# Will this change to a Trainium2 kernel pass its check?

The kernel runs 3 model parts in a row (gte, moonl, ernie) on the 8 cores of one Trainium2 chip. It is written with Tile and Bass and kept as a source tree under src/, which a build step joins into one file. The check builds it, runs it in the instruction-level simulator with the race detector on, and compares the outputs with a reference. The source before the change passes.

## The change

~~~diff
--- a/src/common/consts.py
+++ b/src/common/consts.py
@@ -9,7 +9,7 @@
 PLAN = stack(
     CONST, CONST_END,
     ("id_f", (P, P), F32), ("id", (P, P), BF), ("ones", (P, P), BF), ("mask_f", (P, P), F32), ("mask", (P, P), BF), ("swap_f", (P, P), F32),
-    ("b_rows", (2, 256), BF), ("qkb", (P, 4), F32), ("pick", (P, 2), F32), ("par_rows", (NROWS, P), BF), ("par", (P, NROWS), F32), ("ecs_rows", (1, 128), BF), ("ecs_rep", (1, 2, 64, 2), BF), ("ecs", (P, 2), F32), ("eps", (P, 2), F32), ("zero", (P, 256), BF),
+    ("b_rows", (2, 256), BF), ("qkb", (P, 4), F32), ("pick", (P, 2), F32), ("par_rows", (NROWS, P), BF), ("par", (P, NROWS), F32), ("ecs_rows", (1, 128), BF), ("ecs_rep", (1, 2, 64, 2), BF), ("ecs", (P, 2), F32), ("eps", (P, 2), F32), ("zero", (P, 16), BF), ("hello", (16, 8, 16), BF),
 )
 def tables(nc):
     r, i = np.divmod(np.arange(P), 16)
--- a/src/common/exchange.py
+++ b/src/common/exchange.py
@@ -6,6 +6,9 @@
 GOT = 16
 def to_all(k, dst, src, arrived, kind, pattern, **sizes):
     k.nc.gpsimd.remote_dma_broadcast_einops(dst, src, remote_sem=arrived, local_sem=k.s.sent, sizes=sizes or None, **{kind: pattern})
+def hello(k):
+    k.nc.gpsimd.wait_ge(k.s.ones, 2)
+    to_all(k, k.c.hello[:], k.c.zero[0:16, 0:16], k.s.hi, "repeat", "R p f -> S p R f")
 def to_partner(k, dst, src, arrived):
     for arm in k.nc.gpsimd.switch_core_id(n=ARMS):
         peer = get_hbm_peer(arm.pa)
--- a/src/common/sems.py
+++ b/src/common/sems.py
@@ -7,9 +7,9 @@
     "nz", "ns", "nc", "nq", "ng", "nl", "nr", "nt", "no",
     "mtd", "op", "gt", "up", "ga", "hd", "dn", "pt", "su",
     "rod", "rop", "mt8", "mtp", "mtc", "lt", "la", "lx", "lz", "ltt", "rk", "rq", "qx", "lp", "kn", "ke", "qo", "ko", "rx", "y1", "y3",
-    "kp", "kev_a", "kev_d", "eq", "er", "erp", "es", "em", "emp", "ew", "ev", "en", "eo", "ex", "eg", "eh", "ed", "ef", "ey",
+    "kp", "kev_a", "kev_d", "eq", "er", "erp", "es", "em", "emp", "ew", "ev", "en", "eo", "er2", "er3", "ex", "eg", "eh", "ed", "ef", "ey",
     "rwp", "rw",
-    "xa", "xx1", "xp1", "l0", "xk", "xl", "xn", "xr", "xm", "xx2", "xp2", "l1", "xy", "xo", "xh", "x2A", "xf", "sent",
+    "hi", "xa", "xx1", "xp1", "l0", "xk", "xl", "xn", "xr", "xm", "xx2", "xp2", "l1", "xy", "xo", "xh", "x2A", "xf", "sent",
     "done0", "done1", "done2",
 )
 def make(tc):
--- /dev/null
+++ b/src/common/warm.py
@@ -0,0 +1,5 @@
+from src.common.isa import spread
+def keep(k, n, bank):
+    for _ in range(n):
+        k.nc.tensor.matmul(k.bank.f32(bank, 512).rearrange("p (x n) -> p x n", x=4), k.c.ones[:], spread(k.c.ones[:], 1, 4), start=True, stop=True)
+
--- a/src/ernie/keys.py
+++ b/src/ernie/keys.py
@@ -16,7 +16,7 @@
     s = k.s
     engine, copy, sem = (k.nc.scalar, k.nc.scalar.copy, s.kev_a) if g % 2 else (k.nc.vector, k.nc.vector.tensor_copy, s.kev_d)
     if g < 2:
-        engine.wait_ge(s.sent, 10 * SENT)
+        engine.wait_ge(s.sent, 11 * SENT)
     engine.wait_ge(s.kp, g + 1)
     first = GROUPS[g][0]
     copy(k.e.kT[:, first : first + len(GROUPS[g])].rearrange("p t n -> p (t n)"), bank(k, g)).then_inc(sem, 1)
--- a/src/ernie/mlp.py
+++ b/src/ernie/mlp.py
@@ -1,19 +1,18 @@
 from src.common import exchange, norms
-from src.common.exchange import FIRST_GOT, GOT
+from src.common.exchange import FIRST_GOT
 from src.common.isa import ACT, ALU
 from src.common.stream import landed
 from src.ernie.config import FT
 def pe(k):
     pe, e, s = k.nc.tensor, k.e, k.s
-    h = e.h2A[:].rearrange("p r (t i) -> p t r i", t=8)
     for name in ("ewg", "ewu", "ewd"):
         landed(k, pe, name)
-    pe.wait_ge(s.xh, GOT)
+    pe.wait_ge(s.er3, 2)
     for w, bank in ((e.ewg, 4), (e.ewu, 5)):
-        out = k.bank.f32(bank, 72).rearrange("p (f r i) -> p f r i", f=FT, r=8)
+        out = k.bank.f32(bank, 72).rearrange("p (f n) -> p f n", f=FT)
         for f in range(FT):
             for t in range(8):
-                last = pe.matmul(out[:, f], w[:, t, f * 128 : f * 128 + 128], h[:, t], start=t == 0, stop=t == 7)
+                last = pe.matmul(out[:, f], w[:, t, f * 128 : f * 128 + 128], e.h2A[:, t, :], start=t == 0, stop=t == 7)
         last.then_inc(s.eg, 1)
     pe.wait_ge(s.eh, 2)
     y = k.bank.f32(6, 192).rearrange("p (t n) -> p t n", t=8)
--- a/src/ernie/oproj.py
+++ b/src/ernie/oproj.py
@@ -18,6 +18,14 @@
     for t in range(8):
         last = pe.matmul(k.bank.f32(3, 3), k.c.ones[:], e.esq2[:, t, :], start=t == 0, stop=t == 7)
     last.then_inc(s.ns, 1)
+    pe.wait_ge(s.no, 7)
+    for t in range(8):
+        last = pe.transpose(k.bank.bf(4, 1024, rows=(0, 3))[:, t * 128 : t * 128 + 128], e.eh2[:, t, :], k.c.id[:])
+    last.then_inc(s.er2, 1)
+    pe.wait_ge(s.xh, GOT)
+    for t in range(8):
+        last = pe.transpose(k.bank.bf(5, 192)[:, 24 * t : 24 * t + 24], e.h2R[:, t * 128 : t * 128 + 128], k.c.id[:24, :24])
+    last.then_inc(s.er2, 1)
 def act(k):
     act, e, s = k.nc.scalar, k.e, k.s
     act.wait_ge(s.ex, 3)
@@ -38,12 +46,16 @@
     dve.wait_ge(s.ng, 6)
     dve.wait_ge(s.nr, 6)
     dve.tensor_tensor(e.eh2[:], e.exg2[:], spread(e.ers2[:], 1, 8), op=ALU.mult).then_inc(s.no, 1)
+    dve.wait_ge(s.er2, 1)
+    dve.tensor_copy(e.hrow[:], k.bank.bf(4, 1024, rows=(0, 3))).then_inc(s.er3, 1)
+    dve.wait_ge(s.er2, 2)
+    dve.tensor_copy(e.h2A[:].rearrange("p t n -> p (t n)"), k.bank.bf(5, 192)).then_inc(s.er3, 1)
 def pool(k):
     pool, e, s = k.nc.gpsimd, k.e, k.s
     flat = lambda t: t[:].rearrange("p t n -> p (t n)")
     pool.wait_ge(s.ex, 1)
     exchange.to_partner(k, e.xoR[:], e.xoS[:], s.xo)
-    pool.wait_ge(s.no, 7)
-    exchange.to_all(k, e.h2A[:], flat(e.eh2), s.xh, "repeat", "R p f -> S p R f")
+    pool.wait_ge(s.er3, 1)
+    exchange.to_all(k, e.h2R[:], e.hrow[:], s.xh, "repeat", "R i n -> S (R i) n")
     exchange.to_first(k, [e.x2A[:, r, :] for r in range(8)], flat(e.ex2), s.x2A)
 
--- a/src/ernie/plan.py
+++ b/src/ernie/plan.py
@@ -2,7 +2,7 @@
 from src.common.isa import BF, F32, P
 from src.moonl import plan as moonl
 LATER = moonl.KEEP["latA"][0]
-KEEP = {**stack(LATER, LATER + 2 * KB, ("h2A", (P, 8, 24), BF), ("x2A", (P, 8, 24), F32)), **stack(LATER + 2 * KB, LATER + 5 * KB, ("parts", (P, 8, 192), BF))}
+KEEP = {**stack(LATER, LATER + 2 * KB, ("h2R", (24, 1024), BF)), **stack(LATER + 2 * KB, LATER + 5 * KB, ("parts", (P, 8, 192), BF)), **stack(LATER + 5 * KB, LATER + 6 * KB, ("x2A", (P, 8, 24), F32))}
 CACHE = stack(W3, END, ("kc", (P, 6, 11, 128), BF), ("vc", (P, 6, 11, 128), BF))
 TURNED = stack(moonl.ACT_END, ACTS_END, ("kT", (P, 66, 128), BF))
 PROJ = {**stack(W1, W1 + 16 * KB, ("ewq", (P, 8, 1024), BF)), **stack(W1 + 38 * KB, W3, ("ewk", (P, 8, 128), BF), ("ewv", (P, 8, 128), BF))}
@@ -12,9 +12,9 @@
     ("x6", (P, 2, 8, 3), BF), ("xoR", (P, 8, 3), F32), ("pad", (P, 928), BF),
     ("esq", (P, 2, 8, 3), BF), ("exg", (P, 2, 8, 3), F32), ("ers", (P, 6), F32), ("eh6", (P, 2, 8, 3), BF), ("qk", (P, 10, 6), F32), ("et", (P, 9, 6), F32), ("eq6", (P, 9, 6), BF),
     ("m1", (P, 48), F32), ("m2", (P, 48), F32), ("m3", (48, 1), F32), ("dg", (48, 48), BF), ("pT", (P, 11, 48), BF), ("pn", (P, 48), F32), ("pvn", (P, 48), F32), ("tot", (P, 48), F32),
-    ("emix", (P, 48), BF), ("xoS", (P, 8, 3), F32), ("ex2", (P, 8, 3), F32), ("esq2", (P, 8, 3), BF), ("exg2", (P, 8, 3), F32), ("ers2", (P, 3), F32), ("eh2", (P, 8, 3), BF),
+    ("emix", (P, 48), BF), ("xoS", (P, 8, 3), F32), ("ex2", (P, 8, 3), F32), ("esq2", (P, 8, 3), BF), ("exg2", (P, 8, 3), F32), ("ers2", (P, 3), F32), ("eh2", (P, 8, 3), BF), ("h2A", (P, 8, 24), BF),
     ("eact", (P, 72), F32), ("ehid", (P, 3, 24), BF), ("epart", (P, 192), BF), ("yT", (P, 8, 24), BF),
 )
-ROWS = stack(moonl.ACT["mhid"][0], moonl.ACT["mpart"][0], ("erows", (24, 1024), BF))
+ROWS = {**stack(moonl.ACT["mhid"][0], moonl.ACT["mpart"][0], ("erows", (24, 1024), BF)), **stack(moonl.ACT["mact"][0] + 2 * KB, moonl.ACT["mhid"][0], ("hrow", (3, 1024), BF))}
 PLAN = {**KEEP, **CACHE, **TURNED, **PROJ, **MLP, **ACTS, **ROWS}
 
--- a/src/gte/attn.py
+++ b/src/gte/attn.py
@@ -1,5 +1,6 @@
 from types import SimpleNamespace
 from src.common import attention, exchange
+from src.common.exchange import GOT
 from src.gte.config import SCALE, TILES
 def describe(k):
     nc, g = k.nc, k.g
@@ -39,6 +40,7 @@
     k.nc.tensor.wait_ge(k.s.ones, 2)
     attention.pe(k, a)
 def pool(k):
+    k.nc.gpsimd.wait_ge(k.s.hi, GOT)
     k.nc.gpsimd.wait_ge(k.s.nm, 3)
     exchange.to_all(k, k.g.recv[:], k.g.mix[:], k.s.xa, "rearrange", "R (S j) x n -> S (x j) R n", j=8)
 
--- a/src/gte/qkv.py
+++ b/src/gte/qkv.py
@@ -20,6 +20,7 @@
         elif b == 1:
             pe.wait_ge(s.xt_a, 2)
             pe.wait_ge(s.xt_d, 3)
+            pe.wait_ge(s.tab, 2)
         else:
             pe.wait_ge(s.wh, 8)
         cols = bass.ds(mine * 320, 320) if b == 2 else slice(320 * b, 320 * b + 320)
@@ -30,7 +31,6 @@
             last.then_inc(s.qk, 1)
     landed(k, pe, "wv")
     landed(k, pe, "bv")
-    pe.wait_ge(s.tab, 2)
     for i, (_, tiles) in enumerate(VBANKS):
         if i == 2:
             pe.wait_ge(s.raw, 1)
--- a/src/gte/turn.py
+++ b/src/gte/turn.py
@@ -1,6 +1,8 @@
 from src.common.isa import ALU, spread
 from src.common.stream import landed
+from src.common import warm
 from src.gte.loads import ORDER
+WARM = (2, 2, 2, 2, 4)
 def place(engine_copy, dst, src, tile):
     for part in range(2):
         col = (128 * tile - 128 + 64 * part) % 640
@@ -8,9 +10,9 @@
         last = engine_copy(out, src[:, :, 64 * part : 64 * part + 64].rearrange("p t (j r) -> p t r j", r=8))
     return last
 def x_bank(k, n):
-    return k.bank.bf(n % 2, 768).rearrange("p (t n) -> p t n", t=6)
+    return k.bank.all[:, 1024 * (n % 2) : 1024 * (n % 2) + 1024].rearrange("p (b n) -> p b n", b=2)[:, :, 0:384].rearrange("p b (t n) -> p b t n", t=3)
 def table_bank(k, j):
-    return k.bank.bf(2 + j, 640)
+    return k.bank.bf(6 + j, 640)
 def pe(k):
     pe, g, s = k.nc.tensor, k.g, k.s
     pe.wait_ge(s.boot, 17)
@@ -19,8 +21,9 @@
         if n >= 2:
             pe.wait_ge(s.xt_a if n % 2 else s.xt_d, n // 2)
         for t in range(6):
-            last = pe.transpose(x_bank(k, n)[:, t, :], g.x[:, tile, t::6], k.c.id[:])
+            last = pe.matmul(x_bank(k, n)[:, t // 3, t % 3, :], g.x[:, tile, t::6], k.c.id[:], start=True, stop=True)
         last.then_inc(s.xp, 1)
+        warm.keep(k, WARM[n], 5)
     pe.wait_ge(s.par_in, 64)
     for part in range(2):
         last = pe.transpose(k.bank.bf(4, 2, at=2 * part), k.c.b_rows[:, 128 * part : 128 * part + 128], k.c.id[:2, :2])
@@ -39,7 +42,9 @@
     last.then_inc(s.own, 1)
 def evacuate(k, engine_copy, engine, n, sem):
     engine.wait_ge(k.s.xp, n + 1)
-    place(engine_copy, k.g.xT[:], x_bank(k, n), ORDER[n]).then_inc(sem, 1)
+    for b in range(2):
+        last = place(engine_copy, k.g.xT[:, 3 * b : 3 * b + 3], x_bank(k, n)[:, b], ORDER[n])
+    last.then_inc(sem, 1)
 def table(k, engine_copy, engine, j, dst):
     engine.wait_ge(k.s.csp, j + 2)
     for tile in range(5):
--- a/src/moonl/attn.py
+++ b/src/moonl/attn.py
@@ -41,7 +41,7 @@
     attention.pe(k, a)
 def pool(k):
     m = k.m
-    k.nc.gpsimd.wait_ge(k.s.sent, 8 * SENT)
+    k.nc.gpsimd.wait_ge(k.s.sent, 9 * SENT)
     k.nc.gpsimd.wait_ge(k.s.nm, 5)
     exchange.to_all(k, m.mixR[:], m.mix[:], k.s.xm, "rearrange", "R (S i) b n -> S (b i) R n", i=16)
 
--- a/src/moonl/proj.py
+++ b/src/moonl/proj.py
@@ -65,7 +65,7 @@
     rotate(dve, s.rq, 0, (m.qr[:, 0], m.qr[:, 1]), halves[:, :, 0], halves[:, :, 1], cos, sin, [m.mt[:, j] for j in range(4)])
 def pool(k):
     pool, m, s = k.nc.gpsimd, k.m, k.s
-    pool.wait_ge(s.sent, 3 * SENT)
+    pool.wait_ge(s.sent, 4 * SENT)
     pool.wait_ge(s.lx, 1)
     exchange.to_all(k, m.krA[64:96], m.krT[64:96, :], s.xk, "repeat", "R p f -> S p R f")
     pool.wait_ge(s.lz, 1)
--- a/src/schedule.py
+++ b/src/schedule.py
@@ -1,5 +1,6 @@
 from types import SimpleNamespace
 from src.common import arena, attention, consts, params, sems, stream
+from src.common import exchange, warm
 from src.common.exchange import FIRST_GOT, SENT
 from src.ernie import attn as e_attn
 from src.ernie import keys as e_keys
@@ -56,12 +57,13 @@
     consts.pool_loads(k)
     g_turn.pool(k)
     g_qkv.pool(k)
+    exchange.hello(k)
     attention.pool(k, k.ga)
     g_attn.pool(k)
     g_oproj.pool(k)
-    m_inp.pool(k)
     for t in range(8):
         m_reorder.pool(k, t)
+    m_inp.pool(k)
     g_mlp.pool(k)
     m_proj.pool(k)
     m_lift.pool(k)
@@ -74,9 +76,11 @@
     e_oproj.pool(k)
     m_rows.pool(k)
     e_mlp.pool(k)
-    nc.gpsimd.wait_ge(s.sent, 17 * SENT)
+    nc.gpsimd.wait_ge(s.sent, 18 * SENT)
 def pe(k):
     k.pid_pe = k.nc.tensor.partition_id()
+    k.nc.tensor.wait_ge(k.s.ones, 1)
+    warm.keep(k, 4, 7)
     g_turn.pe(k)
     g_qkv.pe(k)
     g_attn.pe(k, k.ga)
~~~

## Review

The diff shrinks the constant zero from 256 to 16 columns and adds a hello tile in src/common/consts.py. Where are zero and ones written, which semaphore counts does ones get, and where in memory does the constant stack lie?

~~~text
$ cat -n src/common/consts.py | sed -n '1,75p'
1	import numpy as np
2	from src.common.arena import CONST, CONST_END, stack
3	from src.common.isa import BF, F32, P
4	BIG = -float(2**100)
5	ROWS = {"gte_g_a": (0, 6), "gte_b_a": (6, 6), "gte_g_m": (12, 6), "gte_b_m": (18, 6), "moonl_g_a": (24, 8), "moonl_g_m": (32, 8),
6	        "moonl_g_c": (40, 2), "ernie_g_a": (42, 8), "ernie_g_m": (50, 8)}
7	NROWS = 58
8	PARAMS = 13
9	PLAN = stack(
10	    CONST, CONST_END,
11	    ("id_f", (P, P), F32), ("id", (P, P), BF), ("ones", (P, P), BF), ("mask_f", (P, P), F32), ("mask", (P, P), BF), ("swap_f", (P, P), F32),
12	    ("b_rows", (2, 256), BF), ("qkb", (P, 4), F32), ("pick", (P, 2), F32), ("par_rows", (NROWS, P), BF), ("par", (P, NROWS), F32), ("ecs_rows", (1, 128), BF), ("ecs_rep", (1, 2, 64, 2), BF), ("ecs", (P, 2), F32), ("eps", (P, 2), F32), ("zero", (P, 256), BF),
13	)
14	def tables(nc):
15	    r, i = np.divmod(np.arange(P), 16)
16	    token = 8 * i + r
17	    mask = np.where(token[:, None] >= token[None, :], 0.0, BIG).astype(np.float32)
18	    swap = np.zeros((P, P), np.float32)
19	    even = np.arange(0, P, 2)
20	    swap[even + 1, even] = -1.0
21	    swap[even, even + 1] = 1.0
22	    return {"id_f": nc.inline_tensor(np.eye(P, dtype=np.float32), "id_tab"), "mask_f": nc.inline_tensor(mask, "mask_tab"),
23	            "swap_f": nc.inline_tensor(swap, "swap_tab")}
24	def col(k, name):
25	    row, n = ROWS[name]
26	    return k.c.par[:, row : row + n]
27	def act_loads(k):
28	    nc, c, ins, s = k.nc, k.c, k.ins, k.s
29	    nc.scalar.dma_start(c.id_f[:], k.tables["id_f"][:, :]).then_inc(s.boot, 16)
30	    nc.scalar.wait_ge(s.ones, 1)
31	    for j, n in enumerate("qk"):
32	        rows = c.b_rows[j : j + 1, :].rearrange("o (b x h d) -> o b x h d", b=2, x=2, h=2)
33	        bias = ins[f"gte_b_{n}"][:].unsqueeze(0).rearrange("o (h x d) -> o x h d", h=3, x=2)
34	        nc.scalar.dma_start(rows[:, 0], bias[:, :, 0:2]).then_inc(s.par_in, 16)
35	        nc.scalar.dma_start(rows[:, 1, :, 0], bias[:, :, 2]).then_inc(s.par_in, 16)
36	def pool_loads(k):
37	    c, ins, s = k.c, k.ins, k.s
38	    moves = [(c.par_rows[row : row + n, :], ins[name][:].rearrange("(t p) -> t p", p=P)) for name, (row, n) in ROWS.items()]
39	    moves += [(c.ecs_rows[:, 64 * j : 64 * j + 64], ins[f"ernie_{n}"][:, :]) for j, n in enumerate(("cos", "sin"))]
40	    moves += [(getattr(c, n)[:], k.tables[n][:, :]) for n in ("mask_f", "swap_f")]
41	    for dst, src in moves:
42	        k.nc.gpsimd.dma_start(dst, src).then_inc(s.prm, 16)
43	    assert len(moves) == PARAMS
44	def pool(k):
45	    nc, c, s = k.nc, k.c, k.s
46	    nc.gpsimd.memset(c.b_rows[:], 0.0)
47	    nc.gpsimd.memset(c.zero[:], 0.0)
48	    nc.gpsimd.memset(c.eps[:, 0:1], 1e-5)
49	    nc.gpsimd.memset(c.eps[:, 1:2], 1e-6)
50	    nc.gpsimd.memset(c.ones[:], 1.0).then_inc(s.ones, 1)
~~~

Lines 44-50 of src/common/consts.py answer half: Pool clears zero, fills ones and adds 1 to s.ones, so the second count comes from elsewhere and the stack start is not shown. Which lines increment s.ones, who reads zero, and who uses s.tab, s.boot and s.csp?

~~~text
$ grep -rnE 's\.ones|c\.zero|\.zero\b|s\.tab\b|s\.csp|s\.boot|s\.own\b|s\.qk\b|s\.wh\b|s\.raw\b|s\.xt_[ad]' src
src/gte/turn.py:16:    pe.wait_ge(s.boot, 17)
src/gte/turn.py:20:            pe.wait_ge(s.xt_a if n % 2 else s.xt_d, n // 2)
src/gte/turn.py:27:    last.then_inc(s.csp, 1)
src/gte/turn.py:32:        last.then_inc(s.csp, 1)
src/gte/turn.py:39:    last.then_inc(s.own, 1)
src/gte/turn.py:44:    engine.wait_ge(k.s.csp, j + 2)
src/gte/turn.py:47:    last.then_inc(k.s.tab, 1)
src/gte/turn.py:50:    nc.vector.wait_ge(s.boot, 16)
src/gte/turn.py:51:    nc.vector.tensor_copy(c.id[:], c.id_f[:]).then_inc(s.boot, 1)
src/gte/turn.py:56:        evacuate(k, nc.vector.tensor_copy, nc.vector, n, s.xt_d)
src/gte/turn.py:57:    nc.vector.wait_ge(s.csp, 1)
src/gte/turn.py:59:    evacuate(k, nc.vector.tensor_copy, nc.vector, 4, s.xt_d)
src/gte/turn.py:64:        evacuate(k, nc.scalar.copy, nc.scalar, n, s.xt_a)
src/gte/turn.py:67:    k.nc.scalar.wait_ge(k.s.own, 1)
src/gte/turn.py:68:    k.nc.scalar.copy(k.g.xoT[:].rearrange("p t n -> p (t n)"), k.bank.bf(1, 480)).then_inc(k.s.own, 1)
src/gte/attn.py:39:    k.nc.tensor.wait_ge(k.s.ones, 2)
src/gte/qkv.py:16:            pe.wait_ge(s.xt_d, 2)
src/gte/qkv.py:17:            pe.wait_ge(s.xt_a, 1)
src/gte/qkv.py:18:            pe.wait_ge(s.wh, 4)
src/gte/qkv.py:21:            pe.wait_ge(s.xt_a, 2)
src/gte/qkv.py:22:            pe.wait_ge(s.xt_d, 3)
src/gte/qkv.py:24:            pe.wait_ge(s.wh, 8)
src/gte/qkv.py:30:            last.then_inc(s.qk, 1)
src/gte/qkv.py:33:    pe.wait_ge(s.tab, 2)
src/gte/qkv.py:36:            pe.wait_ge(s.raw, 1)
src/gte/qkv.py:47:            act.wait_ge(s.qk, 2 * b + part + 1)
src/gte/qkv.py:49:            act.activation(g.raw[:, b, part, :], block_bank(k, b, part), ACT.Identity, bias=k.c.qkb[:, j : j + 1]).then_inc(s.raw, 1)
src/gte/qkv.py:50:    act.wait_ge(s.ones, 2)
src/gte/qkv.py:58:    dve.wait_ge(s.raw, 2 * b + 2)
src/gte/qkv.py:67:    dve.wait_ge(s.tab, 2)
src/gte/qkv.py:82:            pool.tensor_copy(rows[:, :, 0, x], cols[:, :, 0:2, x]).then_inc(s.wh, 1)
src/gte/qkv.py:83:            pool.tensor_copy(rows[:, :, 1, x, 0], cols[:, :, 2, x]).then_inc(s.wh, 1)
src/gte/qkv.py:84:    pool.memset(g.v[:, :, :, 64:65], 1.0).then_inc(s.ones, 1)
src/gte/oproj.py:37:    dve.wait_ge(s.own, 2)
src/ernie/mlp.py:41:    k.nc.gpsimd.memset(k.e.x2A[:, 1:8, :], 0.0).then_inc(k.s.ones, 1)
src/ernie/mlp.py:42:    k.nc.gpsimd.memset(k.e.parts[:, 1:8, :], 0.0).then_inc(k.s.ones, 1)
src/ernie/mlp.py:43:    k.nc.gpsimd.wait_ge(k.s.ones, 5)
src/moonl/proj.py:26:    last.then_inc(s.qk, 1)
src/moonl/proj.py:38:    last.then_inc(s.qk, 1)
src/moonl/proj.py:49:    act.wait_ge(s.qk, 8)
(49 lines in all)
~~~

src/gte/qkv.py:84 supplies the second count of s.ones on Pool, behind src/common/consts.py:50, and no reader of zero was in the part shown. In src/gte/qkv.py, which banks do the blocks use beside the new table banks 6 and 7 and the waits of lines 16 to 36?

~~~text
$ cat -n src/gte/qkv.py | sed -n '1,80p'
1	from concourse import bass
2	from src.common.isa import ACT, ALU, spread
3	from src.common.stream import landed
4	BANKS = ((4, 5), (6, 7), (0, 1))
5	VBANKS = ((2, (0, 1)), (3, (2, 3)), (4, (4,)))
6	def block_bank(k, b, part):
7	    return k.bank.f32(BANKS[b][part], 320)
8	def v_bank(k, i):
9	    bank, tiles = VBANKS[i]
10	    return k.bank.f32(bank, 192 * len(tiles)).rearrange("p (t n) -> p t n", n=192)
11	def pe(k):
12	    pe, g, s = k.nc.tensor, k.g, k.s
13	    mine = k.pid_pe % 2
14	    for b in range(3):
15	        if b == 0:
16	            pe.wait_ge(s.xt_d, 2)
17	            pe.wait_ge(s.xt_a, 1)
18	            pe.wait_ge(s.wh, 4)
19	            pe.wait_ge(s.par, 1)
20	        elif b == 1:
21	            pe.wait_ge(s.xt_a, 2)
22	            pe.wait_ge(s.xt_d, 3)
23	        else:
24	            pe.wait_ge(s.wh, 8)
25	        cols = bass.ds(mine * 320, 320) if b == 2 else slice(320 * b, 320 * b + 320)
26	        w = g.wqh if b == 2 else g.wkh
27	        for part in range(2):
28	            for t in range(6):
29	                last = pe.matmul(block_bank(k, b, part), w[:, t, part, :], g.xT[:, t, cols], start=t == 0, stop=t == 5)
30	            last.then_inc(s.qk, 1)
31	    landed(k, pe, "wv")
32	    landed(k, pe, "bv")
33	    pe.wait_ge(s.tab, 2)
34	    for i, (_, tiles) in enumerate(VBANKS):
35	        if i == 2:
36	            pe.wait_ge(s.raw, 1)
37	        for j, tile in enumerate(tiles):
38	            pe.matmul(v_bank(k, i)[:, j], k.c.ones[0:1, :], g.bv[:], start=True, stop=False)
39	            for t in range(6):
40	                last = pe.matmul(v_bank(k, i)[:, j], g.xT[:, t, tile * 128 : tile * 128 + 128], g.wv[:, t, :], start=False, stop=t == 5)
41	        last.then_inc(s.vp, 1)
42	def act(k):
43	    act, g, s = k.nc.scalar, k.g, k.s
44	    act.wait_ge(s.par, 1)
45	    for b in range(3):
46	        for part in range(2):
47	            act.wait_ge(s.qk, 2 * b + part + 1)
48	            j = 2 * part + (b < 2)
49	            act.activation(g.raw[:, b, part, :], block_bank(k, b, part), ACT.Identity, bias=k.c.qkb[:, j : j + 1]).then_inc(s.raw, 1)
50	    act.wait_ge(s.ones, 2)
51	    for i, (_, tiles) in enumerate(VBANKS):
52	        act.wait_ge(s.vp, i + 1)
53	        act.copy(g.v[:, tiles[0] : tiles[-1] + 1, :, 0:64], v_bank(k, i).rearrange("p t (h d) -> p t h d", h=3)).then_inc(s.vv, 1)
54	def rotate(k, b, out, cols):
55	    dve, g, s = k.nc.vector, k.g, k.s
56	    both = lambda ap: spread(ap, 1, 2)
57	    dve.wait_ge(s.rp, 4 * b)
58	    dve.wait_ge(s.raw, 2 * b + 2)
59	    x = g.raw[:, b]
60	    dve.tensor_tensor(g.t[:, 1][0:64], x[64:128], both(g.sinT[64:128, cols]), op=ALU.mult).then_inc(s.rp, 1)
61	    dve.tensor_tensor(g.t[:, 1][64:128], x[0:64], both(g.sinT[0:64, cols]), op=ALU.mult).then_inc(s.rp, 1)
62	    dve.tensor_tensor(g.t[:, 0], x, both(g.cosT[:, cols]), op=ALU.mult).then_inc(s.rp, 1)
63	    dve.wait_ge(s.rp, 4 * b + 3)
64	    dve.tensor_tensor(out, g.t[:, 0], g.t[:, 1], op=ALU.add).then_inc(s.rp, 1)
65	def dve(k):
66	    dve, g, s = k.nc.vector, k.g, k.s
67	    dve.wait_ge(s.tab, 2)
68	    for b in range(2):
69	        cols = slice(320 * b, 320 * b + 320)
70	        rotate(k, b, g.kk[:, :, cols], cols)
71	    rotate(k, 2, g.q[:], bass.ds(k.pid_dve % 2 * 320, 320))
72	    dve.wait_ge(s.rp, 12)
73	    for j, (out, cols) in enumerate(((slice(0, 320), slice(0, 320)), (slice(320, 384), slice(256, 320)), (slice(384, 640), slice(0, 256)))):
74	        dve.tensor_scalar(g.qm[:, out], g.q[:, 0, cols], k.c.pick[:, min(j, 1) : min(j, 1) + 1], None, op0=ALU.mult).then_inc(s.rp, 1)
75	def pool(k):
76	    pool, g, s = k.nc.gpsimd, k.g, k.s
77	    for dst, src, name in ((g.wkh, g.wk, "wk"), (g.wqh, g.wq, "wq")):
78	        rows = dst[:].rearrange("p t b (x h d) -> p t b x h d", x=2, h=2)
79	        cols = src[:].rearrange("p t (h x d) -> p t h x d", h=3, x=2)
80	        landed(k, pool, name)
~~~

The grep placed the s.csp steps in src/gte/turn.py, and the s.own steps there and in src/gte/oproj.py:37. Which banks and waits do the x, parameter, table and own steps of that file have?

~~~text
$ cat -n src/gte/turn.py | sed -n '1,68p'
1	from src.common.isa import ALU, spread
2	from src.common.stream import landed
3	from src.gte.loads import ORDER
4	def place(engine_copy, dst, src, tile):
5	    for part in range(2):
6	        col = (128 * tile - 128 + 64 * part) % 640
7	        out = dst[:, :, col : col + 64].rearrange("p t (r j) -> p t r j", r=8)
8	        last = engine_copy(out, src[:, :, 64 * part : 64 * part + 64].rearrange("p t (j r) -> p t r j", r=8))
9	    return last
10	def x_bank(k, n):
11	    return k.bank.bf(n % 2, 768).rearrange("p (t n) -> p t n", t=6)
12	def table_bank(k, j):
13	    return k.bank.bf(2 + j, 640)
14	def pe(k):
15	    pe, g, s = k.nc.tensor, k.g, k.s
16	    pe.wait_ge(s.boot, 17)
17	    for n, tile in enumerate(ORDER):
18	        landed(k, pe, f"x{tile}")
19	        if n >= 2:
20	            pe.wait_ge(s.xt_a if n % 2 else s.xt_d, n // 2)
21	        for t in range(6):
22	            last = pe.transpose(x_bank(k, n)[:, t, :], g.x[:, tile, t::6], k.c.id[:])
23	        last.then_inc(s.xp, 1)
24	    pe.wait_ge(s.par_in, 64)
25	    for part in range(2):
26	        last = pe.transpose(k.bank.bf(4, 2, at=2 * part), k.c.b_rows[:, 128 * part : 128 * part + 128], k.c.id[:2, :2])
27	    last.then_inc(s.csp, 1)
28	    pe.wait_ge(s.cs4, 3)
29	    for j in range(2):
30	        for tile in range(5):
31	            last = pe.transpose(table_bank(k, j)[:, 128 * tile : 128 * tile + 128], g.cs4[:, tile, j, :], k.c.id[:])
32	        last.then_inc(s.csp, 1)
33	def pe_own(k):
34	    pe, g, s = k.nc.tensor, k.g, k.s
35	    landed(k, pe, "xo")
36	    pe.wait_ge(s.dg, 8)
37	    for t in range(6):
38	        last = pe.transpose(k.bank.bf(1, 480)[:, 80 * t : 80 * t + 80], g.xo[:, t * 128 : t * 128 + 128], k.c.id[:80, :80])
39	    last.then_inc(s.own, 1)
40	def evacuate(k, engine_copy, engine, n, sem):
41	    engine.wait_ge(k.s.xp, n + 1)
42	    place(engine_copy, k.g.xT[:], x_bank(k, n), ORDER[n]).then_inc(sem, 1)
43	def table(k, engine_copy, engine, j, dst):
44	    engine.wait_ge(k.s.csp, j + 2)
45	    for tile in range(5):
46	        last = place(engine_copy, dst[:].unsqueeze(1), table_bank(k, j)[:, 128 * tile : 128 * tile + 128].unsqueeze(1), tile)
47	    last.then_inc(k.s.tab, 1)
48	def dve(k):
49	    nc, c, s = k.nc, k.c, k.s
50	    nc.vector.wait_ge(s.boot, 16)
51	    nc.vector.tensor_copy(c.id[:], c.id_f[:]).then_inc(s.boot, 1)
52	    for j in range(2):
53	        for q in range(4):
54	            nc.vector.memset(c.pick[32 * q : 32 * q + 32, j : j + 1], float(q % 2 == j))
55	    for n in (0, 2):
56	        evacuate(k, nc.vector.tensor_copy, nc.vector, n, s.xt_d)
57	    nc.vector.wait_ge(s.csp, 1)
58	    nc.vector.tensor_copy(c.qkb[:], k.bank.bf(4, 4)).then_inc(s.par, 1)
59	    evacuate(k, nc.vector.tensor_copy, nc.vector, 4, s.xt_d)
60	    table(k, nc.vector.tensor_copy, nc.vector, 0, k.g.cosT)
61	def act(k):
62	    nc, s = k.nc, k.s
63	    for n in (1, 3):
64	        evacuate(k, nc.scalar.copy, nc.scalar, n, s.xt_a)
65	    table(k, nc.scalar.copy, nc.scalar, 1, k.g.sinT)
66	def act_own(k):
67	    k.nc.scalar.wait_ge(k.s.own, 1)
68	    k.nc.scalar.copy(k.g.xoT[:].rearrange("p t n -> p (t n)"), k.bank.bf(1, 480)).then_inc(k.s.own, 1)
~~~

The diff and the files show tables now in banks 6 and 7, block 1 held by s.tab 2 (moved by the diff to just after the waits of qkv.py:21-22), v banks 2 and 3 behind s.xt_a 2, and block 2 behind s.xt_d 3. The diff raises four s.sent waits: which waits, exchange calls and zero readers exist in src/, and in what order do they run?

~~~text
$ grep -rnE 'sent\b|SENT|to_all\(|to_partner\(|to_first\(|remote_dma|switch_core_id|\bzero\b' src
src/gte/mlp.py:48:    exchange.to_partner(k, g.psum[:], g.part[:], s.xp1)
src/gte/attn.py:43:    exchange.to_all(k, k.g.recv[:], k.g.mix[:], k.s.xa, "rearrange", "R (S j) x n -> S (x j) R n", j=8)
src/gte/rows.py:16:    exchange.to_first(k, [k.g.land0[:, r, :] for r in range(8)], k.g.rows[:], k.s.l0)
src/gte/oproj.py:45:    exchange.to_partner(k, g.x1T[:, 1], g.x1T[:, 0], s.xx1)
src/ernie/mlp.py:47:    exchange.to_first(k, [e.parts[:, r, :] for r in range(8)], e.epart[:], s.xf)
src/ernie/oproj.py:45:    exchange.to_partner(k, e.xoR[:], e.xoS[:], s.xo)
src/ernie/oproj.py:47:    exchange.to_all(k, e.h2A[:], flat(e.eh2), s.xh, "repeat", "R p f -> S p R f")
src/ernie/oproj.py:48:    exchange.to_first(k, [e.x2A[:, r, :] for r in range(8)], flat(e.ex2), s.x2A)
src/ernie/keys.py:1:from src.common.exchange import SENT
src/ernie/keys.py:19:        engine.wait_ge(s.sent, 10 * SENT)
src/moonl/proj.py:3:from src.common.exchange import SENT
src/moonl/proj.py:68:    pool.wait_ge(s.sent, 3 * SENT)
src/moonl/proj.py:70:    exchange.to_all(k, m.krA[64:96], m.krT[64:96, :], s.xk, "repeat", "R p f -> S p R f")
src/moonl/proj.py:72:    exchange.to_all(k, m.latA[:].rearrange("p r t n -> p r (t n)"), m.latT[:].rearrange("p t n -> p (t n)"), s.xl, "repeat", "R p f -> S p R f")
src/moonl/proj.py:74:    exchange.to_all(k, m.qA[0:64], m.qn[:], s.xn, "rearrange", "R (h d) S n -> S d R (h n)", h=2)
src/moonl/proj.py:76:    exchange.to_all(k, m.qA[64:96], m.qr[:].rearrange("p x h n -> p x (h n)"), s.xr, "rearrange", "R (S d) x c -> S (x d) R c", d=16)
src/moonl/mlp.py:42:    exchange.to_partner(k, k.m.mrecv[:], k.m.mpart[:], k.s.xp2)
src/moonl/mlp.py:44:    exchange.to_partner(k, k.e.x6[:, 1], k.e.x6[:, 0], k.s.xy)
src/moonl/attn.py:3:from src.common.exchange import SENT
src/moonl/attn.py:44:    k.nc.gpsimd.wait_ge(k.s.sent, 8 * SENT)
src/moonl/attn.py:46:    exchange.to_all(k, m.mixR[:], m.mix[:], k.s.xm, "rearrange", "R (S i) b n -> S (b i) R n", i=16)
src/moonl/rows.py:16:    exchange.to_first(k, [k.m.land1[:, r, :] for r in range(8)], k.m.mrows[:], k.s.l1)
src/moonl/oproj.py:41:    exchange.to_partner(k, k.m.h2[:, 1], k.m.h2[:, 0], k.s.xx2)
src/schedule.py:3:from src.common.exchange import FIRST_GOT, SENT
src/schedule.py:77:    nc.gpsimd.wait_ge(s.sent, 17 * SENT)
src/common/consts.py:12:    ("b_rows", (2, 256), BF), ("qkb", (P, 4), F32), ("pick", (P, 2), F32), ("par_rows", (NROWS, P), BF), ("par", (P, NROWS), F32), ("ecs_rows", (1, 128), BF), ("ecs_rep", (1, 2, 64, 2), BF), ("ecs", (P, 2), F32), ("eps", (P, 2), F32), ("zero", (P, 256), BF),
src/common/consts.py:47:    nc.gpsimd.memset(c.zero[:], 0.0)
src/common/exchange.py:3:SENT = 16
src/common/exchange.py:7:def to_all(k, dst, src, arrived, kind, pattern, **sizes):
src/common/exchange.py:8:    k.nc.gpsimd.remote_dma_broadcast_einops(dst, src, remote_sem=arrived, local_sem=k.s.sent, sizes=sizes or None, **{kind: pattern})
src/common/exchange.py:9:def to_partner(k, dst, src, arrived):
src/common/exchange.py:10:    for arm in k.nc.gpsimd.switch_core_id(n=ARMS):
src/common/exchange.py:12:        k.nc.gpsimd.remote_dma(dst, src, remote_sem=arrived, local_sem=k.s.sent, pid=peer.peer_pid, routing_id=peer.peer_routing_id,
src/common/exchange.py:14:def route_to_first(arm):
src/common/exchange.py:17:def to_first(k, slots, src, arrived):
src/common/exchange.py:18:    for arm in k.nc.gpsimd.switch_core_id(n=ARMS):
src/common/exchange.py:21:            first, mask = route_to_first(arm)
src/common/exchange.py:23:            k.nc.gpsimd.remote_dma(slots[r], src, remote_sem=arrived, local_sem=k.s.sent, pid=first.pnc, routing_id=first.rid, dma_engine_mask=mask)
src/common/exchange.py:25:        if r == 0 or FIRST_BITS[r] < SENT:
src/common/exchange.py:26:            k.nc.gpsimd.sem_inc(k.s.sent, SENT - FIRST_BITS.get(r, 0))
(41 lines in all)
~~~

The diff puts hello on Pool and swaps m_inp.pool with m_reorder.pool in src/schedule.py: what stands ahead and behind on Pool there?

~~~text
$ cat -n src/schedule.py | sed -n '24,100p'
24	from src.moonl import oproj as m_oproj
25	from src.moonl import plan as m_plan
26	from src.moonl import proj as m_proj
27	from src.moonl import reorder as m_reorder
28	from src.moonl import rows as m_rows
29	def loads(k):
30	    s, gate = k.s, stream.gate
31	    items = g_loads.own(k) + m_loads.queries(k)
32	    items += [gate(s.nm, 3)] + g_loads.up_w(k)
33	    items += [gate(s.no, 1)] + g_loads.down_w(k) + m_loads.latent(k) + m_loads.out_w(k)[:4]
34	    items += [gate(s.pt, 1), gate(s.up, 4)] + m_loads.out_w(k)[4:] + m_loads.gate_w(k)
35	    items += [gate(s.rq, 6), gate(s.qx, 1)] + m_loads.up_w(k)[:5]
36	    items += [gate(s.nm, 5)] + m_loads.up_w(k)[5:]
37	    items += [gate(s.no, 5)] + m_loads.down_w(k) + e_loads.keys(k)
38	    items += [gate(s.pt, 2)] + e_loads.proj(k) + e_loads.values(k) + e_loads.out_w(k) + e_loads.mlp_w(k)
39	    return items
40	def sp(k):
41	    nc, s = k.nc, k.s
42	    first = g_loads.inputs(k) + g_loads.out_w(k) + g_loads.gate_w(k)
43	    stream.issue(k, first, window=sems.RING)
44	    k.pid = nc.sync.partition_id()
45	    rest = loads(k)
46	    k.at = stream.places(first + rest)
47	    stream.issue(k, rest, len(first))
48	    for arrived, n, done in ((s.l0, 2, s.done0), (s.l1, 4, s.done1)):
49	        nc.sync.wait_ge(s.rw, n)
50	        nc.sync.wait_ge(arrived, FIRST_GOT)
51	        nc.sync.nop().then_inc(done, 1)
52	def pool(k):
53	    nc, s = k.nc, k.s
54	    consts.pool(k)
55	    g_qkv.pool_zeros(k)
56	    consts.pool_loads(k)
57	    g_turn.pool(k)
58	    g_qkv.pool(k)
59	    attention.pool(k, k.ga)
60	    g_attn.pool(k)
61	    g_oproj.pool(k)
62	    m_inp.pool(k)
63	    for t in range(8):
64	        m_reorder.pool(k, t)
65	    g_mlp.pool(k)
66	    m_proj.pool(k)
67	    m_lift.pool(k)
68	    g_rows.pool(k)
69	    attention.pool(k, k.ma)
70	    e_mlp.clear(k)
71	    m_attn.pool(k)
72	    m_oproj.pool(k)
73	    m_mlp.pool(k)
74	    e_oproj.pool(k)
75	    m_rows.pool(k)
76	    e_mlp.pool(k)
77	    nc.gpsimd.wait_ge(s.sent, 17 * SENT)
78	def pe(k):
79	    k.pid_pe = k.nc.tensor.partition_id()
80	    g_turn.pe(k)
81	    g_qkv.pe(k)
82	    g_attn.pe(k, k.ga)
83	    g_turn.pe_own(k)
84	    params.pe(k)
85	    g_oproj.pe(k)
86	    g_mlp.pe(k)
87	    m_inp.pe(k)
88	    m_proj.pe(k)
89	    g_rows.pe(k)
90	    m_lift.pe(k)
91	    m_attn.pe(k, k.ma)
92	    m_oproj.pe(k)
93	    m_mlp.pe(k, lambda g: [e_keys.pe(k, n) for n in range(3 * g, 3 * g + 3)])
94	    e_qkv.pe(k)
95	    e_attn.pe(k)
96	    m_rows.pe(k)
97	    e_oproj.pe(k)
98	    e_mlp.pe(k)
99	    e_mlp.finish_pe(k)
100	def act(k):
~~~

Adding hello at the head of the exchange order gives xa 2, xx1 3, xp1 4, so moonl/proj.py:68 matches 4; the other three waits on s.sent lie one higher too. schedule.py:69-71 runs e_mlp.clear before m_attn.pool. The diff moves x2A to LATER plus 5 KB: which moonl tiles lie there, and where are mact and mhid?

~~~text
$ cat -n src/moonl/plan.py | sed -n '1,60p'
1	from src.common.arena import ACTS, ACTS_END, END, KB, LAND, LAND_END, W0, W1, W2, W3, stack
2	from src.common.isa import BF, F32, P
3	KEEP = stack(LAND + 16 * KB, LAND_END, ("land1", (64, 8, 1024), BF), ("latA", (P, 8, 2, 64), BF), ("krA", (96, 8, 64), BF), ("qA", (96, 8, 128), BF))
4	MLP = stack(W0, W1, ("mwg", (P, 8, 1408), BF), ("mwu", (P, 8, 1408), BF))
5	OUT = stack(W1, W3, ("mwo", (P, 8, 1024), BF), ("mwd", (P, 11, 1024), BF))
6	IN = stack(W3, END, ("wq9", (P, 9, 12, 128), BF), ("wkv", (P, 8, 288), BF), ("lift", (P, 2, 2, 128), BF), ("tab", (64, 2, 16), BF), ("tab8", (64, 2, 8, 16), BF))
7	BASE = ACTS + 1920 + 960 + 1536
8	ATT = stack(
9	    BASE, ACTS_END,
10	    ("msq", (P, 6, 64), BF), ("mxg", (P, 8, 64), F32), ("mrs", (P, 64), F32), ("h", (P, 8, 64), BF), ("csT", (P, 2, 64), BF), ("qn", (P, 8, 64), BF), ("qr", (P, 2, 2, 64), BF),
11	    ("mt", (P, 4, 2, 64), F32), ("kt", (64, 4, 16), F32), ("ss", (64, 1), F32), ("junk", (64, 256), BF), ("lat", (64, 256), BF), ("kr", (64, 32), BF), ("latT", (P, 2, 64), BF),
12	    ("krT", (96, 64), BF), ("latP", (P, 2, 512), BF), ("mq", (96, 2, 512), BF), ("mk", (96, 2, 512), BF), ("mv", (P, 4, 2, 65), BF), ("mpT", (P, 2, 4, 512), BF),
13	    ("mdiag", (P, 8, 128), BF), ("mmx", (P, 8), F32), ("mrc", (P, 2, 4), F32), ("mix", (P, 4, 128), BF),
14	)
15	ACT = stack(
16	    BASE, ACTS_END,
17	    ("mixR", (64, 8, 128), BF), ("x2", (P, 8, 64), F32), ("xg2", (P, 8, 64), F32), ("rs2", (P, 64), F32), ("h2", (P, 2, 8, 64), BF),
18	    ("mact", (P, 2, 512), F32), ("mhid", (P, 11, 128), BF), ("mpart", (P, 512), BF), ("mrecv", (P, 512), BF), ("y1T", (P, 8, 64), BF),
19	)
20	LATE = {**stack(ACT["xg2"][0], ACT["rs2"][0], ("mu", (P, 512), F32)), **stack(ACT["mact"][0], ACT["mhid"][0], ("mrows", (64, 1024), BF)),
21	        **stack(ACT["mpart"][0], ACT["y1T"][0], ("sq2", (P, 8, 64), BF), ("mixT", (P, 8, 64), BF))}
22	ACT_END = ACT["y1T"][0] + 1024
23	PLAN = {**KEEP, **MLP, **OUT, **IN, **ATT, **ACT, **LATE}
~~~

The exchange order was settled by the grep and schedule.py:52-77. The diff changes what src/ernie/mlp.py receives and clear writes x2A on Pool at line 41: which waits stand before that memset, and which engines use banks 4 to 6 there?

~~~text
$ cat -n src/ernie/mlp.py | sed -n '1,60p'
1	from src.common import exchange, norms
2	from src.common.exchange import FIRST_GOT, GOT
3	from src.common.isa import ACT, ALU
4	from src.common.stream import landed
5	from src.ernie.config import FT
6	def pe(k):
7	    pe, e, s = k.nc.tensor, k.e, k.s
8	    h = e.h2A[:].rearrange("p r (t i) -> p t r i", t=8)
9	    for name in ("ewg", "ewu", "ewd"):
10	        landed(k, pe, name)
11	    pe.wait_ge(s.xh, GOT)
12	    for w, bank in ((e.ewg, 4), (e.ewu, 5)):
13	        out = k.bank.f32(bank, 72).rearrange("p (f r i) -> p f r i", f=FT, r=8)
14	        for f in range(FT):
15	            for t in range(8):
16	                last = pe.matmul(out[:, f], w[:, t, f * 128 : f * 128 + 128], h[:, t], start=t == 0, stop=t == 7)
17	        last.then_inc(s.eg, 1)
18	    pe.wait_ge(s.eh, 2)
19	    y = k.bank.f32(6, 192).rearrange("p (t n) -> p t n", t=8)
20	    for m in range(8):
21	        for f in range(FT):
22	            last = pe.matmul(y[:, m, :], e.ewd[:, f, m * 128 : m * 128 + 128], e.ehid[:, f, :], start=f == 0, stop=f == FT - 1)
23	    last.then_inc(s.ed, 1)
24	def act(k):
25	    act, e, s = k.nc.scalar, k.e, k.s
26	    act.preload_act_table(ACT.Silu)
27	    act.wait_ge(s.eg, 1)
28	    act.activation(e.eact[:], k.bank.f32(4, 72), ACT.Silu).then_inc(s.eh, 1)
29	    act.wait_ge(s.ed, 1)
30	    act.copy(e.epart[:], k.bank.f32(6, 192)).then_inc(s.ed, 1)
31	def dve(k):
32	    dve, e, s = k.nc.vector, k.e, k.s
33	    dve.wait_ge(s.eg, 2)
34	    dve.wait_ge(s.eh, 1)
35	    dve.tensor_tensor(e.ehid[:].rearrange("p f n -> p (f n)"), e.eact[:], k.bank.f32(5, 72), op=ALU.mult).then_inc(s.eh, 1)
36	    dve.wait_ge(s.ed, 2)
37	    dve.tensor_copy(e.parts[:, 0, :], e.epart[:]).then_inc(s.ef, 1)
38	def clear(k):
39	    k.nc.gpsimd.wait_ge(k.s.ko, 2)
40	    k.nc.gpsimd.wait_ge(k.s.qo, 2)
41	    k.nc.gpsimd.memset(k.e.x2A[:, 1:8, :], 0.0).then_inc(k.s.ones, 1)
42	    k.nc.gpsimd.memset(k.e.parts[:, 1:8, :], 0.0).then_inc(k.s.ones, 1)
43	    k.nc.gpsimd.wait_ge(k.s.ones, 5)
44	def pool(k):
45	    e, s = k.e, k.s
46	    k.nc.gpsimd.wait_ge(s.ed, 2)
47	    exchange.to_first(k, [e.parts[:, r, :] for r in range(8)], e.epart[:], s.xf)
48	def finish_pe(k):
49	    pe, e, s = k.nc.tensor, k.e, k.s
50	    pe.wait_ge(s.ef, 2)
51	    pe.wait_ge(s.xf, FIRST_GOT)
52	    for r in range(8):
53	        last = pe.matmul(k.bank.f32(7, 192), k.c.id[:], e.parts[:, r, :], start=r == 0, stop=r == 7)
54	    last.then_inc(s.ey, 1)
55	    pe.wait_ge(s.ey, 2)
56	    for t in range(8):
57	        last = pe.transpose(k.bank.bf(0, 1024, rows=(0, 24))[:, t * 128 : t * 128 + 128], e.yT[:, t, :], k.c.id[:])
58	    last.then_inc(s.rwp, 1)
59	def finish_dve(k):
60	    dve, e, s = k.nc.vector, k.e, k.s
~~~

latA, krA and qA fill 2048, 1024 and 2048 bytes per partition from LATER, so x2A starts where qA ends; clear waits s.ko 2 and s.qo 2 first. mrows takes the first 2 KB of mact, hrow the next 2. What bounds LAND, ACTS and CONST, and which tiles lie beyond LATER plus 5 KB?

~~~text
$ grep -rnE 'LAND|ACTS|CONST|\bKB\b|ACT_END|LATER|def bf|def f32|self\.all|bank_all|\(8, 512|16384|4096' src
src/gte/plan.py:1:from src.common.arena import ACTS, ACTS_END, KB, LAND, W0, W1, W2, W3, stack
src/gte/plan.py:3:KEEP = stack(LAND, LAND + 16 * KB, ("land0", (80, 8, 768), BF), ("recv", (40, 8, 192), BF))
src/gte/plan.py:6:WD = stack(W3 - 18 * KB, W3, ("wd", (P, 12, 768), BF))
src/gte/plan.py:13:    ACTS, ACTS_END,
src/gte/plan.py:17:OWN = stack(ACTS_END - 3 * KB, ACTS_END, ("xo", (80, 768), BF), ("xoT", (P, 6, 80), BF))
src/gte/plan.py:19:    ACTS + 1920, ACTS_END - 3 * KB,
src/ernie/plan.py:1:from src.common.arena import ACTS_END, END, KB, W0, W1, W3, stack
src/ernie/plan.py:4:LATER = moonl.KEEP["latA"][0]
src/ernie/plan.py:5:KEEP = {**stack(LATER, LATER + 2 * KB, ("h2A", (P, 8, 24), BF), ("x2A", (P, 8, 24), F32)), **stack(LATER + 2 * KB, LATER + 5 * KB, ("parts", (P, 8, 192), BF))}
src/ernie/plan.py:7:TURNED = stack(moonl.ACT_END, ACTS_END, ("kT", (P, 66, 128), BF))
src/ernie/plan.py:8:PROJ = {**stack(W1, W1 + 16 * KB, ("ewq", (P, 8, 1024), BF)), **stack(W1 + 38 * KB, W3, ("ewk", (P, 8, 128), BF), ("ewv", (P, 8, 128), BF))}
src/ernie/plan.py:10:ACTS = stack(
src/ernie/plan.py:19:PLAN = {**KEEP, **CACHE, **TURNED, **PROJ, **MLP, **ACTS, **ROWS}
src/moonl/plan.py:1:from src.common.arena import ACTS, ACTS_END, END, KB, LAND, LAND_END, W0, W1, W2, W3, stack
src/moonl/plan.py:3:KEEP = stack(LAND + 16 * KB, LAND_END, ("land1", (64, 8, 1024), BF), ("latA", (P, 8, 2, 64), BF), ("krA", (96, 8, 64), BF), ("qA", (96, 8, 128), BF))
src/moonl/plan.py:7:BASE = ACTS + 1920 + 960 + 1536
src/moonl/plan.py:9:    BASE, ACTS_END,
src/moonl/plan.py:16:    BASE, ACTS_END,
src/moonl/plan.py:22:ACT_END = ACT["y1T"][0] + 1024
src/common/arena.py:3:KB = 1024
src/common/arena.py:4:CONST, CONST_END = 16 * KB, 21 * KB
src/common/arena.py:5:LAND, LAND_END = 21 * KB, 58 * KB
src/common/arena.py:6:ACTS, ACTS_END = 58 * KB, 97 * KB
src/common/arena.py:7:W0, W1, W2, W3, END = 97 * KB, 142 * KB, 154 * KB, 186 * KB, 223 * KB + 512
src/common/arena.py:23:        self.all = nc.alloc_psum_tensor("banks", [P, 8 * BANK], F32)
src/common/arena.py:24:    def f32(self, bank, cols, rows=(0, P), at=0):
src/common/arena.py:25:        return self.all[rows[0]:rows[1], bank * BANK + at : bank * BANK + at + cols]
src/common/arena.py:26:    def bf(self, bank, cols, rows=(0, P), at=0):
src/common/arena.py:27:        return self.all[rows[0]:rows[1], bank * BANK + at // 2 : bank * BANK + (at + cols) // 2].bitcast(BF)
src/common/consts.py:2:from src.common.arena import CONST, CONST_END, stack
src/common/consts.py:10:    CONST, CONST_END,
~~~

The diff moves m_inp.pool behind m_reorder.pool in src/schedule.py:62-64. Which waits, writes and increments do the Pool functions of src/moonl hold, and can m_reorder.pool stand waiting for something that m_inp.pool must first deliver?

~~~text
$ grep -rnE 'def pool|pool\.|gpsimd|def moves|def engine|k\.s\.mt|engine\.' src/moonl
src/moonl/proj.py:66:def pool(k):
src/moonl/proj.py:67:    pool, m, s = k.nc.gpsimd, k.m, k.s
src/moonl/proj.py:68:    pool.wait_ge(s.sent, 3 * SENT)
src/moonl/proj.py:69:    pool.wait_ge(s.lx, 1)
src/moonl/proj.py:71:    pool.wait_ge(s.lz, 1)
src/moonl/proj.py:73:    pool.wait_ge(s.qx, 1)
src/moonl/proj.py:75:    pool.wait_ge(s.rq, 6)
src/moonl/mlp.py:40:def pool(k):
src/moonl/mlp.py:41:    k.nc.gpsimd.wait_ge(k.s.pt, 2)
src/moonl/mlp.py:43:    k.nc.gpsimd.wait_ge(k.s.y3, 1)
src/moonl/attn.py:42:def pool(k):
src/moonl/attn.py:44:    k.nc.gpsimd.wait_ge(k.s.sent, 8 * SENT)
src/moonl/attn.py:45:    k.nc.gpsimd.wait_ge(k.s.nm, 5)
src/moonl/rows.py:14:def pool(k):
src/moonl/rows.py:15:    k.nc.gpsimd.wait_ge(k.s.rw, 3)
src/moonl/reorder.py:13:def pool(k, t):
src/moonl/reorder.py:14:    pool, m, s = k.nc.gpsimd, k.m, k.s
src/moonl/reorder.py:18:        pool.wait_ge(s.rod, t)
src/moonl/reorder.py:19:        pool.wait_ge(s.rop, 2 * t)
src/moonl/reorder.py:22:        pool.tensor_copy(out, source(k, t)[:, h, :, 64:96].rearrange("p r (x d) -> p x r d", x=2)).then_inc(s.rop, 1)
src/moonl/lift.py:37:def pool(k):
src/moonl/lift.py:38:    pool, m, s = k.nc.gpsimd, k.m, k.s
src/moonl/lift.py:39:    pool.memset(m.mv[:, :, :, 64:65], 1.0).then_inc(s.ones, 1)
src/moonl/lift.py:40:    pool.wait_ge(s.ones, 3)
src/moonl/lift.py:41:    pool.wait_ge(s.xk, GOT)
src/moonl/lift.py:43:        pool.tensor_copy(blocks(m.mk[64:96, h]), from_cores(m.krA[64:96])).then_inc(s.ko, 1)
src/moonl/inp.py:29:def pool(k):
src/moonl/inp.py:30:    pool, m, s = k.nc.gpsimd, k.m, k.s
src/moonl/inp.py:32:    pool.tensor_copy(m.tab8[:], spread(m.tab[:], 2, 8)).then_inc(s.mt8, 1)
src/moonl/oproj.py:27:    k.nc.scalar.wait_ge(k.s.mtd, 3)
src/moonl/oproj.py:28:    k.nc.scalar.copy(m.mixT[:].rearrange("p r n -> p (r n)"), k.bank.bf(6, 512)).then_inc(k.s.mtd, 1)
src/moonl/oproj.py:39:def pool(k):
src/moonl/oproj.py:40:    k.nc.gpsimd.wait_ge(k.s.no, 5)
~~~

LATER is 21+16+16=53 KB, so x2A begins at 58 KB, where ACTS starts and LAND ends; hello fits CONST only subject to the stack sum. Pool reorder waits s.rod t at src/moonl/reorder.py:18, and mt8 comes from inp.py:32. Which tiles open ACTS, who waits s.mt8, and in what order does Vector run reorder and inp?

~~~text
$ grep -rnE '^    \("|^    (moonl|ACTS|BASE)[A-Za-z_.+* 0-9"\[\]]*, |s\.mt8|tab8\[|s\.rod|s\.rop, [^2]|m_reorder\.|m_inp\.[adp]|landed\(k, pool' src
src/gte/plan.py:9:    ("x", (P, 5, 768), BF), ("cs", (P, 2, 5, 32), BF), ("cs4", (P, 5, 2, 128), BF), ("wq", (P, 6, 192), BF), ("wk", (P, 6, 192), BF), ("wv", (P, 6, 192), BF),
src/gte/plan.py:10:    ("wqh", (P, 6, 2, 128), BF), ("wkh", (P, 6, 2, 128), BF), ("bv", (1, 192), BF), ("xT", (P, 6, 640), BF),
src/gte/plan.py:14:    ("mix", (64, 5, 192), BF), ("cosT", (P, 640), BF), ("sinT", (P, 640), BF), ("raw", (P, 3, 2, 320), BF), ("q", (P, 2, 320), BF), ("qm", (P, 640), BF), ("kk", (P, 2, 640), BF), ("t", (P, 2, 2, 320), BF),
src/gte/plan.py:15:    ("v", (P, 5, 3, 65), BF), ("pT", (P, 2, 5, 320), BF), ("diag", (P, 8, 128), BF), ("mx", (P, 8), F32), ("rc", (64, 2, 5), F32),
src/gte/plan.py:20:    ("y0T", (P, 6, 80), BF), ("rows", (80, 768), BF), ("zb", (P, 6, 80), BF), ("z", (P, 6, 80), F32), ("c", (P, 6, 80), F32), ("xg", (P, 6, 80), F32), ("sq", (P, 6, 80), BF),
src/gte/plan.py:21:    ("rs", (P, 80), F32), ("x1", (P, 6, 80), F32), ("x1T", (P, 2, 6, 80), BF), ("act", (P, 2, 480), F32), ("hid", (P, 12, 160), BF), ("part", (P, 480), BF),
src/gte/plan.py:22:    ("psum", (P, 480), BF), ("u", (P, 480), F32), ("mT", (P, 6, 80), BF),
src/gte/qkv.py:80:        landed(k, pool, name)
src/ernie/plan.py:12:    ("x6", (P, 2, 8, 3), BF), ("xoR", (P, 8, 3), F32), ("pad", (P, 928), BF),
src/ernie/plan.py:13:    ("esq", (P, 2, 8, 3), BF), ("exg", (P, 2, 8, 3), F32), ("ers", (P, 6), F32), ("eh6", (P, 2, 8, 3), BF), ("qk", (P, 10, 6), F32), ("et", (P, 9, 6), F32), ("eq6", (P, 9, 6), BF),
src/ernie/plan.py:14:    ("m1", (P, 48), F32), ("m2", (P, 48), F32), ("m3", (48, 1), F32), ("dg", (48, 48), BF), ("pT", (P, 11, 48), BF), ("pn", (P, 48), F32), ("pvn", (P, 48), F32), ("tot", (P, 48), F32),
src/ernie/plan.py:15:    ("emix", (P, 48), BF), ("xoS", (P, 8, 3), F32), ("ex2", (P, 8, 3), F32), ("esq2", (P, 8, 3), BF), ("exg2", (P, 8, 3), F32), ("ers2", (P, 3), F32), ("eh2", (P, 8, 3), BF),
src/ernie/plan.py:16:    ("eact", (P, 72), F32), ("ehid", (P, 3, 24), BF), ("epart", (P, 192), BF), ("yT", (P, 8, 24), BF),
src/moonl/proj.py:16:    pe.wait_ge(s.rod, 8)
src/moonl/proj.py:17:    pe.wait_ge(s.rop, 16)
src/moonl/reorder.py:10:        dve.wait_ge(s.rod, t)
src/moonl/reorder.py:12:    dve.tensor_copy(out, source(k, t)[:, :, :, 0:64]).then_inc(s.rod, 1)
src/moonl/reorder.py:16:        landed(k, pool, "mwq")
src/moonl/reorder.py:18:        pool.wait_ge(s.rod, t)
src/moonl/reorder.py:22:        pool.tensor_copy(out, source(k, t)[:, h, :, 64:96].rearrange("p r (x d) -> p x r d", x=2)).then_inc(s.rop, 1)
src/moonl/plan.py:10:    ("msq", (P, 6, 64), BF), ("mxg", (P, 8, 64), F32), ("mrs", (P, 64), F32), ("h", (P, 8, 64), BF), ("csT", (P, 2, 64), BF), ("qn", (P, 8, 64), BF), ("qr", (P, 2, 2, 64), BF),
src/moonl/plan.py:11:    ("mt", (P, 4, 2, 64), F32), ("kt", (64, 4, 16), F32), ("ss", (64, 1), F32), ("junk", (64, 256), BF), ("lat", (64, 256), BF), ("kr", (64, 32), BF), ("latT", (P, 2, 64), BF),
src/moonl/plan.py:12:    ("krT", (96, 64), BF), ("latP", (P, 2, 512), BF), ("mq", (96, 2, 512), BF), ("mk", (96, 2, 512), BF), ("mv", (P, 4, 2, 65), BF), ("mpT", (P, 2, 4, 512), BF),
src/moonl/plan.py:13:    ("mdiag", (P, 8, 128), BF), ("mmx", (P, 8), F32), ("mrc", (P, 2, 4), F32), ("mix", (P, 4, 128), BF),
src/moonl/plan.py:17:    ("mixR", (64, 8, 128), BF), ("x2", (P, 8, 64), F32), ("xg2", (P, 8, 64), F32), ("rs2", (P, 64), F32), ("h2", (P, 2, 8, 64), BF),
src/moonl/plan.py:18:    ("mact", (P, 2, 512), F32), ("mhid", (P, 11, 128), BF), ("mpart", (P, 512), BF), ("mrecv", (P, 512), BF), ("y1T", (P, 8, 64), BF),
src/moonl/inp.py:14:    pe.wait_ge(s.mt8, 1)
src/moonl/inp.py:17:        last = pe.transpose(pt[:, 64 * j : 64 * j + 64], m.tab8[:, j].rearrange("p r d -> p (r d)"), k.c.id[:64, :64])
src/moonl/inp.py:31:    landed(k, pool, "mtab")
src/moonl/inp.py:32:    pool.tensor_copy(m.tab8[:], spread(m.tab[:], 2, 8)).then_inc(s.mt8, 1)
src/schedule.py:62:    m_inp.pool(k)
src/schedule.py:64:        m_reorder.pool(k, t)
src/schedule.py:87:    m_inp.pe(k)
src/schedule.py:109:    m_inp.act(k)
src/schedule.py:126:    g_mlp.dve(k, lambda g: [m_reorder.dve(k, t) for t in (2 * g, 2 * g + 1)])
src/schedule.py:127:    m_inp.dve(k)
src/common/consts.py:11:    ("id_f", (P, P), F32), ("id", (P, P), BF), ("ones", (P, P), BF), ("mask_f", (P, P), F32), ("mask", (P, P), BF), ("swap_f", (P, P), F32),
src/common/consts.py:12:    ("b_rows", (2, 256), BF), ("qkb", (P, 4), F32), ("pick", (P, 2), F32), ("par_rows", (NROWS, P), BF), ("par", (P, NROWS), F32), ("ecs_rows", (1, 128), BF), ("ecs_rep", (1, 2, 64, 2), BF), ("ecs", (P, 2), F32), ("eps", (P, 2), F32), ("zero", (P, 256), BF),
~~~

gte/plan.py puts mix first in ACTS with 5*192*2=1920 bytes; BASE follows y0T and rows, so x2A meets only mix among the tiles printed. schedule.py:126-127 runs Vector reorder before m_inp, closing that order. Which steps use banks 4 and 5, and does m_rows read one that the new transposes overwrite?

~~~text
$ grep -rnE 'bank\.(bf|f32)\([45a-jl-z]|(def (act|dve).*$)|s\.rwp|bank\.bf\([0-9], 1024|s\.er[p]?, |BANKS? =|s\.no, 7' src/ernie
src/ernie/mlp.py:13:        out = k.bank.f32(bank, 72).rearrange("p (f r i) -> p f r i", f=FT, r=8)
src/ernie/mlp.py:24:def act(k):
src/ernie/mlp.py:28:    act.activation(e.eact[:], k.bank.f32(4, 72), ACT.Silu).then_inc(s.eh, 1)
src/ernie/mlp.py:31:def dve(k):
src/ernie/mlp.py:35:    dve.tensor_tensor(e.ehid[:].rearrange("p f n -> p (f n)"), e.eact[:], k.bank.f32(5, 72), op=ALU.mult).then_inc(s.eh, 1)
src/ernie/mlp.py:57:        last = pe.transpose(k.bank.bf(0, 1024, rows=(0, 24))[:, t * 128 : t * 128 + 128], e.yT[:, t, :], k.c.id[:])
src/ernie/mlp.py:58:    last.then_inc(s.rwp, 1)
src/ernie/mlp.py:65:    dve.wait_ge(s.rwp, 3)
src/ernie/mlp.py:66:    dve.tensor_copy(e.erows[:], k.bank.bf(0, 1024, rows=(0, 24))).then_inc(s.done2, 1)
src/ernie/attn.py:7:    return k.bank.f32(b, COLS * n).rearrange("p (t c) -> p t c", c=COLS)
src/ernie/attn.py:10:    pe.wait_ge(s.er, 3)
src/ernie/attn.py:13:    new = k.bank.f32(5, COLS)
src/ernie/attn.py:37:def act(k):
src/ernie/attn.py:43:    act.activation(e.pn[:], k.bank.f32(5, COLS), ACT.Exp, scale=SCALE).then_inc(s.ew, 1)
src/ernie/attn.py:44:def dve(k):
src/ernie/attn.py:50:    dve.tensor_tensor(e.m1[:], e.m1[:], k.bank.f32(5, COLS), op=ALU.max).then_inc(s.em, 1)
src/ernie/qkv.py:6:def act(k):
src/ernie/qkv.py:28:    pe.wait_ge(s.er, 1)
src/ernie/qkv.py:29:    pe.matmul(k.bank.f32(2, 54), k.c.swap_f[:], e.qk[:, 0:9].rearrange("p j n -> p (j n)"), start=True, stop=True).then_inc(s.erp, 1)
src/ernie/qkv.py:30:def dve(k):
src/ernie/qkv.py:39:    dve.tensor_copy(e.qk[:].rearrange("p j n -> p (j n)"), k.bank.f32(1, 60)).then_inc(s.er, 1)
src/ernie/qkv.py:40:    dve.wait_ge(s.er, 1)
src/ernie/qkv.py:41:    dve.tensor_scalar(e.et[:], e.qk[:, 0:9], k.c.ecs[:, 0:1], None, op0=ALU.mult).then_inc(s.er, 1)
src/ernie/qkv.py:42:    dve.wait_ge(s.er, 2)
src/ernie/qkv.py:43:    dve.wait_ge(s.erp, 1)
src/ernie/qkv.py:44:    dve.scalar_tensor_tensor(e.eq6[:].rearrange("p j n -> p (j n)"), k.bank.f32(2, 54), k.c.ecs[:, 1:2], e.et[:].rearrange("p j n -> p (j n)"), op0=ALU.mult, op1=ALU.add).then_inc(s.er, 1)
src/ernie/oproj.py:21:def act(k):
src/ernie/oproj.py:27:def dve(k):
src/ernie/oproj.py:46:    pool.wait_ge(s.no, 7)
~~~

The last grep showed bank 5 read in ernie/attn.py:43 and 50; it did not show the banks of m_rows, and scores at attn.py:7 take a variable bank. That question and whether the library accepts the core index in the partition axis of h2R stay open. Does the changed kernel pass with every count and placement that was worked through?

## Verdict

1. The change adds hello and warm matmuls, moves x and table banks, receives h2 as rows, and moves x2A.
2. Pool raises s.ones at consts.py:50 and qkv.py:84, both ahead of hello, so its wait for 2 needs no later Pool step; zero is cleared before ones. Warm waits for the first count.
3. Tables now use banks 6 and 7. Block 1 waits for s.tab 2; block 2 in banks 0 and 1 follows s.xt_d 3, and v banks 2 and 3 follow s.xt_a 2.
4. Hello makes the send order hello, xa, xx1, xp1, xk, xl, xn, xr, l0, xm, xx2; the new thresholds 4, 9 and 11 match, and the total is 18.
5. x2A starts at 58 KB, the start of ACTS. Among printed tiles only gte mix lies there; its send is covered by m_proj's wait for 4 sends, ahead of e_mlp.clear.
6. hrow takes the second 2 KB of mact, mrows the first. The constants' shapes, without any padding, sum to 4400 bytes per partition; CONST has 5120.
7. Vector runs reorder before m_inp, and mt8 is awaited by PE in inp.py:14, so the Pool swap closes no cycle seen.
8. Open: m_rows's bank against banks 4 and 5, the start of ernie's ACTS stack, and library support for "(R i)" partitions. The last weighs most; likely it is accepted, since "(x j)" already forms partitions.

Forecast: passes.

## The check

~~~text
tile_stack_gte_moonl_ernie.py: 43 modules, 1647 lines
Relative error of output 0 in the simulator: 3.661e-03
Relative error of output 1 in the simulator: 6.452e-03
Relative error of output 2 in the simulator: 8.163e-03
1 passed
~~~

## What the pass rests on

The check passed, with relative errors from 3.661e-03 to 8.163e-03, so no open point fired; it does not say why. The table tiles moved to banks 6 and 7, which block 1 of src/gte/qkv.py overwrites. Does the kernel depend on the s.tab wait that the change moved ahead of block 1?

The wait for s.tab 2 guards banks 6 and 7: Vector copies cosT out of bank 6 and Activation copies sinT out of bank 7, each adding 1 to s.tab. Block 1 of PE then writes those banks. Its other waits, s.xt_a 2 and s.xt_d 3, are met by x copies that precede both table copies on their engines, so they order nothing against the table reads. Without the wait the PE writes and the table reads should be reported as a data race in the banks.

~~~diff
--- a/src/gte/qkv.py
+++ b/src/gte/qkv.py
@@ -20,7 +20,6 @@
         elif b == 1:
             pe.wait_ge(s.xt_a, 2)
             pe.wait_ge(s.xt_d, 3)
-            pe.wait_ge(s.tab, 2)
         else:
             pe.wait_ge(s.wh, 8)
         cols = bass.ds(mine * 320, 320) if b == 2 else slice(320 * b, 320 * b + 320)
~~~

The build should succeed and the simulator's race detector should stop the run with RaceCondition on the PSUM tensor banks, between a PE matmul of block 1 and a table copy by Vector or Activation.

~~~text
tile_stack_gte_moonl_ernie.py: 43 modules, 1646 lines
E   concourse.bass_interp.WorkerRaceCondition: Worker process crashed during simulation: 1 (exit code 1), 2 (exit code 1), 3 (exit code 1), 4 (exit code 1), 5 (exit code 1), 6 (exit code 1), 7 (exit code 1), 8 (exit code 1)
E   Worker 1 raised bass_rust.PsumBankConflict: PSUM bank conflict (core 0): PE WRITE(banks) and the earlier DVE READ(banks) both use PSUM bank 6, partitions 0-31, and nothing orders them: the earlier instruction is DVE instruction #32 and engine PE is only synchronized with DVE instructions through #22. Two engines may not access one 2048-byte PSUM bank within the same 32-partition quadrant at the same time, reads included and whether or not their bytes overlap (here partitions 0-127 on DVE and 0-127 on PE): the bank is one single-ported RAM per partition and the hardware does not arbitrate. On trn2 the NEFF runs to completion and NRT reports TRAINIUM_NC_ERROR_TYPE_PSUM_COLLISION (NRT_EXEC_COMPLETED_WITH_ERR, code 1004), a colliding read can return corrupted data and a colliding Activation or DVE write is mostly dropped; measured for every pairing of a PE write, an Activation read or write and a DVE read or write in one block, clean across quadrants and across banks. Order the two with a semaphore wait, or put them on different banks. (neuron-cc's scheduler fences such pairs, in a p
E   Prior Instruction I-6256 : DVE TensorCopy out=[dt.bfloat16@timed_kernel/cosT_129_set+448:[[640, 128], [1, 64]]] in=[dt.bfloat16@banks_set+6720:[[8192, 128], [1, 8], [8, 8]]]  update:S[tab]++1 layer=timed_kernel
E   Current Instruction I-4111 :  PE Matmult wait:S[xt_d]>=3 out=[dt.float32@banks_set+3072:[[4096, 128], [1, 320]]] in=[dt.bfloat16@timed_kernel/xT_127_set+320:[[3840, 128], [1, 320]], dt.bfloat16@timed_kernel/wkh_125_set:[[1536, 128], [1, 128]]] start_tensor_calc=True stop_tensor_calc=False tile_size=(128, 128) tile_position=(0, 0)  layer=timed_kernel
E   Prior READ AP: PhysicalAccessPattern(ap=[[8192, 128], [1, 8], [8, 8]], offset=6720, dtype=dt.bfloat16, dynamic_ap_info=None, memref='banks', memsetref='banks_set', shape_register=None, bass_ap=None)
E   Current WRITE AP: PhysicalAccessPattern(ap=[[4096, 128], [1, 320]], offset=3072, dtype=dt.float32, dynamic_ap_info=None, memref='banks', memsetref='banks_set', shape_register=None, bass_ap=None)
E   Prior Instruction Traceback:
E     File "test_sim_stack_gte_moonl_ernie.py", line 1161, in test_tile_stack_gte_moonl_ernie
E       _rtest()
E     File "test_sim_stack_gte_moonl_ernie.py", line 867, in test_tile_stack_gte_moonl_ernie
E       _ret = tile_stack_gte_moonl_ernie_kernel(tc, ins, outs)
E     File "src/main.py:6, in tile_stack_gte_moonl_ernie_kernel
E       schedule__run(tc, ins, outs)
E     File "src/schedule.py:151, in schedule__run
E       program(k)
E     File "src/schedule.py:125, in schedule__dve
E       gte_turn__dve(k)
E     File "src/gte/turn.py:65, in gte_turn__dve
E       gte_turn__table(k, nc.vector.tensor_copy, nc.vector, 0, k.g.cosT)
E     File "src/gte/turn.py:51, in gte_turn__table
E       last = gte_turn__place(engine_copy, dst[:].unsqueeze(1), gte_turn__table_bank(k, j)[:, 128 * tile : 128 * tile + 128].unsqueeze(1), tile)
E     File "src/gte/turn.py:10, in gte_turn__place
E       last = engine_copy(out, src[:, :, 64 * part : 64 * part + 64].rearrange("p t (j r) -> p t r j", r=8))
E   Current Instruction Traceback:
E     File "test_sim_stack_gte_moonl_ernie.py", line 1161, in test_tile_stack_gte_moonl_ernie
E       _rtest()
E     File "test_sim_stack_gte_moonl_ernie.py", line 867, in test_tile_stack_gte_moonl_ernie
E       _ret = tile_stack_gte_moonl_ernie_kernel(tc, ins, outs)
E     File "src/main.py:6, in tile_stack_gte_moonl_ernie_kernel
E       schedule__run(tc, ins, outs)
E     File "src/schedule.py:151, in schedule__run
E       program(k)
E     File "src/schedule.py:85, in schedule__pe
E       gte_qkv__pe(k)
E     File "src/gte/qkv.py:29, in gte_qkv__pe
E       last = pe.matmul(gte_qkv__block_bank(k, b, part), w[:, t, part, :], g.xT[:, t, cols], start=t == 0, stop=t == 5)
E   (The other workers' errors are in this exception's `raised`, and on stderr.)
1 failed
~~~

## Why

The change moves the table tiles in src/gte/turn.py from PSUM banks 2 and 3 to banks 6 and 7, which block 1 of src/gte/qkv.py writes, and moves PE's wait for s.tab 2 ahead of that block. With the wait the check passed. With only that wait removed, worker 1 raised PsumBankConflict on bank 6, between PE's block 1 matmul and Vector's earlier cosT copy, with nothing ordering the two. The runs do not isolate bank 7, the raised s.sent counts, the hello exchange or the new places of x2A and hrow.

In both passing versions PE waited for s.tab 2 before its matmuls reused the table banks, the v matmuls before the change and block 1 after it; the changed version failed once that wait was removed.

Read before the verdict: src/common/consts.py:1-75, src/gte/qkv.py:1-80, src/gte/turn.py:1-68, src/schedule.py:24-100, src/moonl/plan.py:1-60, src/ernie/mlp.py:1-60.
